# Will this change to a Trainium2 kernel pass its check?

The kernel runs 3 model parts in a row (commandr, nemotron, minicpmd) on the 8 cores of one Trainium2 chip. It is written with Tile and Bass and kept as a source tree under src/, which a build step joins into one file. The check builds it, runs it in the instruction-level simulator with the race detector on, and compares the outputs with a reference. The source before the change passes.

## The change

~~~diff
--- a/src/common/stream.py
+++ b/src/common/stream.py
@@ -1,13 +1,13 @@
 from concourse import mybir
 from src.common.base import BF, P
-SEMS = 16
+SEMS = 24
 PIECE = 4096
 AFTER = mybir.DependencyInfo(mybir.DependencyClass.Sync, mybir.DependencyReason.DATA)
 class Stream:
     def __init__(self, pg, size, depth):
         self.pg, self.size, self.depth = pg, size, depth
         self.sems = [pg.tc.alloc_semaphore(f"stream{i}") for i in range(SEMS)]
-        self.queue, self.open, self.head = [], [], 0
+        self.queue, self.open, self.head, self.count = [], [], 0, 0
         self.views, self.freed, self.sections, self.gate = {}, set(), [], None
     def add(self, loads):
         self.queue += loads
@@ -51,14 +51,16 @@
             _, a, b = src.shape
             step = max(1, PIECE // (2 * b))
             pieces += [(view[:, i : min(a, i + step), :], src[:, i : min(a, i + step), :]) for i in range(0, a, step)]
-        for i, (view, src) in enumerate(pieces):
-            self._start(f"load_{key}_{i}".replace(".", "_"), tile, view, src)
-    def _start(self, name, tile, view, src):
-        tc, sem, made = self.pg.tc, self.sems[len(self.sections) % SEMS], self.sections
-        with tc.tile_critical(name=name, done={(sem, 16): [tile]}) as section:
-            self.pg.nc.sync.dma_start(out=view, in_=src).then_inc(sem, 16)
-        if len(made) >= self.depth:
-            tc.add_manual_dep(section, made[-self.depth].name, AFTER, reason="pieces in flight")
+        tc, nc, made = self.pg.tc, self.pg.nc, self.sections
+        sems = [self.sems[(self.count + i) % SEMS] for i in range(len(pieces))]
+        self.count += len(pieces)
+        with tc.tile_critical(name=f"load_{key}".replace(".", "_"), done={(sem, 16): [tile] for sem in sems}) as section:
+            for i, (view, src) in enumerate(pieces):
+                if i >= self.depth:
+                    nc.sync.wait_ge(sems[i - self.depth], 16)
+                nc.sync.dma_start(out=view, in_=src).then_inc(sems[i], 16)
+        if len(made) > 1:
+            tc.add_manual_dep(section, made[-2].name, AFTER, reason="loads in flight")
         if self.gate is not None:
             tc.add_manual_dep(section, self.gate.ins.name, AFTER, reason="loads keep clear of an exchange")
         made.append(section)
~~~

## Review

The change replaces one critical section per piece with one section per load, and raises SEMS from 16 to 24. How does the whole of src/common/stream.py place tiles, count semaphores and order sections before the change?

~~~text
$ cat -n src/common/stream.py | sed -n '1,80p'
1	from concourse import mybir
2	from src.common.base import BF, P
3	SEMS = 16
4	PIECE = 4096
5	AFTER = mybir.DependencyInfo(mybir.DependencyClass.Sync, mybir.DependencyReason.DATA)
6	class Stream:
7	    def __init__(self, pg, size, depth):
8	        self.pg, self.size, self.depth = pg, size, depth
9	        self.sems = [pg.tc.alloc_semaphore(f"stream{i}") for i in range(SEMS)]
10	        self.queue, self.open, self.head = [], [], 0
11	        self.views, self.freed, self.sections, self.gate = {}, set(), [], None
12	    def add(self, loads):
13	        self.queue += loads
14	    def pace(self, depth):
15	        self.depth = depth
16	    def hold(self, wait):
17	        self.gate = wait
18	    def _fits(self, size):
19	        if not self.open:
20	            return 0
21	        tail = self.open[0][1]
22	        if self.head > tail:
23	            if self.head + size <= self.size:
24	                return self.head
25	            return 0 if size <= tail else None
26	        return self.head if self.head + size <= tail else None
27	    def pump(self):
28	        while self.queue:
29	            key, parts, *name = self.queue[0]
30	            size = -(-sum(2 * v.shape[1] * v.shape[2] for v in parts) // 32) * 32
31	            if name:
32	                slot = self.pg.sb(name[0], [P, size // 2])
33	            else:
34	                at = self._fits(size)
35	                if at is None:
36	                    return
37	                self.open.append((key, at, at + size))
38	                self.head = at + size
39	                slot = self.pg.arena.at("ring", at, [P, size // 2], BF, "w")
40	            self.queue.pop(0)
41	            views, first = [], 0
42	            for src in parts:
43	                p, a, b = src.shape
44	                views.append(slot[0:p, first : first + a * b].rearrange("p (a b) -> p a b", b=b))
45	                first += a * b
46	            self.fill(key, slot, list(zip(views, parts)))
47	            self.views[key] = views
48	    def fill(self, key, tile, copies):
49	        pieces = []
50	        for view, src in copies:
51	            _, a, b = src.shape
52	            step = max(1, PIECE // (2 * b))
53	            pieces += [(view[:, i : min(a, i + step), :], src[:, i : min(a, i + step), :]) for i in range(0, a, step)]
54	        for i, (view, src) in enumerate(pieces):
55	            self._start(f"load_{key}_{i}".replace(".", "_"), tile, view, src)
56	    def _start(self, name, tile, view, src):
57	        tc, sem, made = self.pg.tc, self.sems[len(self.sections) % SEMS], self.sections
58	        with tc.tile_critical(name=name, done={(sem, 16): [tile]}) as section:
59	            self.pg.nc.sync.dma_start(out=view, in_=src).then_inc(sem, 16)
60	        if len(made) >= self.depth:
61	            tc.add_manual_dep(section, made[-self.depth].name, AFTER, reason="pieces in flight")
62	        if self.gate is not None:
63	            tc.add_manual_dep(section, self.gate.ins.name, AFTER, reason="loads keep clear of an exchange")
64	        made.append(section)
65	    def ready(self, key):
66	        return key in self.views
67	    def take(self, key):
68	        self.pump()
69	        self.pg.spare.until(lambda: self.ready(key))
70	        return self.views[key]
71	    def done(self, key):
72	        self.freed.add(key)
73	        while self.open and self.open[0][0] in self.freed:
74	            self.open.pop(0)
75	        self.pump()
76	def k_tiles(w, k0, k1, n0, n1):
77	    return w[P * k0 : P * k1, n0:n1].rearrange("(k p) n -> p k n", p=P)
~~~

The lines show one semaphore per piece, chosen modulo 16, and a dependency on the section depth places back. Whether the changed wait_ge of 16 needs a fresh count is open, and other users of the section interface matter. Where in src/ are Stream, pace, hold, fill, alloc_semaphore and tile_critical used?

~~~text
$ grep -rnE 'Stream\(|\.pace\(|\.hold\(|\.fill\(|\.add\(|alloc_semaphore|tile_critical|\.sections|SEMS|PIECE|k_tiles\(' src
src/nemotron/layer.py:15:    pg.spare.fill(gaps[0])
src/nemotron/layer.py:17:    pg.spare.fill(gaps[1])
src/nemotron/layer.py:20:    pg.stream.hold(wait)
src/nemotron/layer.py:21:    pg.spare.fill(gaps[2])
src/nemotron/layer.py:33:        pg.spare.fill(2000)
src/nemotron/layer.py:38:    pg.stream.pace(4)
src/nemotron/layer.py:43:    pg.stream.pace(1)
src/nemotron/layer.py:50:    pg.stream.pace(4)
src/nemotron/layer.py:57:    pg.stream.pace(1)
src/nemotron/plan.py:41:    out = [("n.qkv", [k_tiles(w, 0, KT, 0, w.shape[1]) for w in (q, k, v)], "n_wqkv")]
src/nemotron/plan.py:42:    out.append(("n.o", [k_tiles(o, 0, HEADS, 0, o.shape[1])]))
src/nemotron/plan.py:43:    out += [(f"n.up{i}", [k_tiles(up, 0, KT, 384 * i, 384 * (i + 1))]) for i in range(FF // 384)]
src/nemotron/plan.py:44:    return out + [(f"n.down{c}", [k_tiles(down, 0, FF // 128, CHUNK * c, CHUNK * (c + 1))]) for c in range(CHUNKS)]
src/schedule.py:50:        pg.stream = Stream(pg, plan.RING, plan.DEPTH)
src/schedule.py:51:        pg.stream.add(plan.loads(ins))
src/commandr/norm.py:11:            pg.stream.fill(f"c.x{t}_{i}", x, [(x[:].unsqueeze(1), src.unsqueeze(1))])
src/commandr/plan.py:32:        out.append((f"c.qkv{k0 // GROUP}", [k_tiles(q, k0, k0 + GROUP, 0, P * HEADS), k_tiles(k, k0, k0 + GROUP, 0, P), k_tiles(v, k0, k0 + GROUP, 0, P)]))
src/commandr/plan.py:35:        out += [(f"c.{n}{j // 2}", [k_tiles(w, 0, KT, *cols)]) for n, w in (("gate", gate), ("up", up))]
src/commandr/plan.py:39:        out.append((f"c.out{c}", [k_tiles(o, 0, HEADS, *cols), k_tiles(down, 0, FT, *cols)]))
src/commandr/plan.py:40:        out += [(f"c.x{c}{t}", [k_tiles(x, t, t + 1, *cols)], "c_xr") for t in range(TILES)]
src/common/stream.py:3:SEMS = 16
src/common/stream.py:4:PIECE = 4096
src/common/stream.py:9:        self.sems = [pg.tc.alloc_semaphore(f"stream{i}") for i in range(SEMS)]
src/common/stream.py:11:        self.views, self.freed, self.sections, self.gate = {}, set(), [], None
src/common/stream.py:46:            self.fill(key, slot, list(zip(views, parts)))
src/common/stream.py:52:            step = max(1, PIECE // (2 * b))
src/common/stream.py:57:        tc, sem, made = self.pg.tc, self.sems[len(self.sections) % SEMS], self.sections
src/common/stream.py:58:        with tc.tile_critical(name=name, done={(sem, 16): [tile]}) as section:
src/common/stream.py:72:        self.freed.add(key)
src/common/stream.py:76:def k_tiles(w, k0, k1, n0, n1):
src/minicpmd/mix.py:14:    pg.stream.hold(meeting.gather((mixT[:], own[:], "R p f -> S p R f", {})))
src/minicpmd/mix.py:15:    pg.spare.fill(5000)
src/minicpmd/mix.py:25:    pg.stream.hold(meeting.gather((every[:], own[:], "R p f -> S p R f", {})))
src/minicpmd/mix.py:26:    pg.spare.fill(5000)
src/minicpmd/query.py:34:    pg.stream.hold(meeting.scatter((got[:], send[:], "R p S x -> S p R x", {})))
src/minicpmd/query.py:35:    pg.spare.fill(5000)
src/minicpmd/layer.py:11:    pg.spare.fill(6000)
src/minicpmd/layer.py:12:    pg.stream.hold(meeting.gather((y[:], first, "R i n -> S (R i) n", {})))
src/minicpmd/layer.py:21:    pg.stream.pace(3)
src/minicpmd/layer.py:24:    pg.stream.pace(1)
(52 lines in all)
~~~

The lines of stream.py do not show who clears a semaphore between two sections. Where does lib/concourse define tile_critical and its done argument?

~~~text
$ grep -rnE 'tile_critical|\bdone\b|def add_manual_dep|def alloc_semaphore' lib/concourse
(library or docs, not printed)
~~~

The grep of src/ shows fill called with loads and from src/commandr/norm.py line 11, and pace set to 1, 3 or 4. The lib/ grep pointed to lib/concourse/tile_rust.pyi lines 734 and 849. What do the lines from 835 on say about the done argument, the semaphore's reset, and a wait inside a body?

~~~text
$ cat -n lib/concourse/tile_rust.pyi | sed -n '835,912p'
(library or docs, not printed)
~~~

The earlier lib/ grep also pointed to lib/concourse/tile_rust.pyi lines 675 and 734. The clearing of a semaphore is still not shown by any read line. What do lines 662 to 741 say about what a manual dependency on a critical section waits for?

~~~text
$ cat -n lib/concourse/tile_rust.pyi | sed -n '662,741p'
(library or docs, not printed)
~~~

In lib/concourse/tile_rust.pyi the comment at lines 671 to 674 says that a Sync dependency waits for the named instruction to finish, with some exceptions, and that, where a section has no done=, the dependency should name not the section but an instruction that comes later, reads what the section wrote and runs in every case. The signature at line 849 gives done no description. Which page of docs/ describes done and the count of its semaphore?

~~~text
$ grep -rnE 'done ?=|done`|tile_critical' docs
(library or docs, not printed)
~~~

The grep pointed to docs/trainium-docs/programming-models/02-tile.md, its section on critical sections, which starts at line 116; it says that values count from the entry of a section. What exactly does it say of waits in the body, of shared semaphores and of one key's completion?

~~~text
$ cat -n docs/trainium-docs/programming-models/02-tile.md | sed -n '116,176p'
(library or docs, not printed)
~~~

The counts of pieces per load are also undecided, and they tell whether 24 semaphores repeat within one load. Which shapes does src/commandr/plan.py give?

~~~text
$ cat -n src/commandr/plan.py | sed -n '1,60p'
1	from src.common.base import P
2	from src.common.stream import k_tiles
3	from src.commandr.config import CHUNK, CHUNKS, FF, FT, HEADS, KT, TILES
4	BUFFERS = {
5	    "c_x": (4096, "c_norm", "c_norm", 6),
6	    "c_xh": (8192, "c_norm", "c_norm", 3),
7	    "c_stats": (192, "c_norm", "c_norm", 2),
8	    "c_small": (8, "c_norm", "c_norm", 24),
9	    "c_hT": (24576, "c_norm", "c_ffn"),
10	    "c_rows": (384, "c_norm", "c_norm", 2),
11	    "c_twice": (768, "c_norm", "c_norm", 2),
12	    "c_cos": (768, "c_norm", "c_ffn"),
13	    "c_sin": (768, "c_norm", "c_ffn"),
14	    "pair_swap": (256, "c_norm", "c_ffn"),
15	    "c_raw": (4608, "c_qkv", "c_ffn"),
16	    "c_qk": (3840, "c_ffn", "c_ffn"),
17	    "c_v": (768, "c_ffn", "c_ffn"),
18	    "c_glu_t": (1536, "c_ffn", "c_ffn", 2),
19	    "c_glu_a": (1536, "c_ffn", "c_ffn", 2),
20	    "c_mixT": (3072, "c_ffn", "n_qkv"),
21	    "c_hidT": (5376, "c_ffn", "n_qkv"),
22	    "c_part": (2048, "c_out", "n_qkv", 5),
23	    "c_xr": (2048, "c_ffn", "n_qkv", 4),
24	    "y0": (1024, "c_out", "end", 3),
25	}
26	BANKS = {"c_flip": (6, 7), "c_qkv": (0, 1, 2, 3, 4, 5), "c_ff": (6, 7, 0), "out_acc": (2, 3, 4, 5, 6, 7)}
27	GROUP = 8
28	def loads(ins):
29	    q, k, v, o, gate, up, down = (ins[f"commandr_w_{n}"] for n in ("q", "k", "v", "o", "gate", "up", "down"))
30	    out = []
31	    for k0 in range(0, KT, GROUP):
32	        out.append((f"c.qkv{k0 // GROUP}", [k_tiles(q, k0, k0 + GROUP, 0, P * HEADS), k_tiles(k, k0, k0 + GROUP, 0, P), k_tiles(v, k0, k0 + GROUP, 0, P)]))
33	    for j in range(0, FT, 2):
34	        cols = (P * j, min(FF, P * (j + 2)))
35	        out += [(f"c.{n}{j // 2}", [k_tiles(w, 0, KT, *cols)]) for n, w in (("gate", gate), ("up", up))]
36	    x = ins["commandr_x"]
37	    for c in range(CHUNKS):
38	        cols = (CHUNK * c, CHUNK * (c + 1))
39	        out.append((f"c.out{c}", [k_tiles(o, 0, HEADS, *cols), k_tiles(down, 0, FT, *cols)]))
40	        out += [(f"c.x{c}{t}", [k_tiles(x, t, t + 1, *cols)], "c_xr") for t in range(TILES)]
41	    return out
~~~

The grep of src/ also pointed to src/nemotron/plan.py lines 41 to 44, with q, k and v in one load. Which shapes do those loads have, and so how many pieces?

~~~text
$ cat -n src/nemotron/plan.py | sed -n '1,50p'
1	from src.common.stream import k_tiles
2	from src.nemotron.config import CHUNK, CHUNKS, FF, HEADS, KT
3	BUFFERS = {
4	    "n_wqkv": (30720, "c_out", "n_qkv"),
5	    "n_rows": (256, "c_norm", "c_ffn", 4),
6	    "n_cos": (384, "c_qkv", "n_qkv"),
7	    "n_sin": (384, "c_qkv", "n_qkv"),
8	    "n_token": (768, "c_qkv", "c_ffn"),
9	    "n_diag": (512, "c_qkv", "c_ffn"),
10	    "n_own": (8, "c_qkv", "c_ffn", 2),
11	    "n_mask0": (256, "c_qkv", "n_qkv"),
12	    "n_mask1": (128, "c_qkv", "n_qkv"),
13	    "n_swap": (256, "c_qkv", "n_qkv"),
14	    "n_h_own": (1152, "n_qkv", "n_up", 2),
15	    "n_hT": (9216, "n_qkv", "n_up"),
16	    "n_raw": (1920, "n_qkv", "n_qkv"),
17	    "n_qk": (1536, "n_qkv", "n_qkv"),
18	    "n_v": (256, "n_qkv", "n_qkv", 2),
19	    "n_mixT": (1152, "n_qkv", "n_out"),
20	    "n_part": (2048, "n_out", "n_out", 4),
21	    "n_d": (768, "n_out", "m_att", 4),
22	    "n_x1": (1536, "n_out", "m_att", 2),
23	    "n_hi": (768, "n_out", "n_down"),
24	    "n_lo": (768, "n_out", "n_down"),
25	    "n_hl": (6144, "n_out", "n_down"),
26	    "n_pos": (768, "n_up", "n_up", 3),
27	    "n_hidT": (3456, "n_up", "m_att"),
28	    "n_first": (1536, "n_down", "n_down"),
29	    "n_rest": (2048, "n_down", "m_att", 3),
30	    "y1": (768, "n_down", "end", 2),
31	    "y1_first": (6144, "n_down", "m_entry"),
32	}
33	BANKS = {
34	    "n_qkv": (4, 5, 6, 7, 0),
35	    "up_acc": (2, 3, 4, 5),
36	    "n_first": (0,),
37	    "rest_acc": (6, 7),
38	}
39	def loads(ins):
40	    q, k, v, o, up, down = (ins[f"nemotron_w_{n}"] for n in ("q", "k", "v", "o", "up", "down"))
41	    out = [("n.qkv", [k_tiles(w, 0, KT, 0, w.shape[1]) for w in (q, k, v)], "n_wqkv")]
42	    out.append(("n.o", [k_tiles(o, 0, HEADS, 0, o.shape[1])]))
43	    out += [(f"n.up{i}", [k_tiles(up, 0, KT, 384 * i, 384 * (i + 1))]) for i in range(FF // 384)]
44	    return out + [(f"n.down{c}", [k_tiles(down, 0, FF // 128, CHUNK * c, CHUNK * (c + 1))]) for c in range(CHUNKS)]
~~~

Lines 147 to 161 of 02-tile.md close own waits (entry count is added) and shared semaphores between sections, but the compile ends where Tile is able to count that the body's increments differ from the highest value listed for a semaphore, as with a repeat of a semaphore in one body. Ring bytes, semaphore supply and load sizes stay open. Do any loads reach 25 pieces, and how does arena.at place and name tensors?

~~~text
$ grep -rnE 'k_tiles\(|^(KT|HEADS|FF|FT|CHUNK|CHUNKS|TILES|D|DM|DIM|P|HIDDEN|WIDTH|RING|DEPTH|KV|[A-Z_, ]+) ?= |rearrange\("\(k p\)|"(m_w|m\.)|out.*\(f?"m\.|stream\.pace|alloc_sbuf_tensor_at' src
src/nemotron/down.py:4:MATMUL_NS = 265
src/nemotron/config.py:1:D, KT = 3072, 24
src/nemotron/config.py:2:HEADS, E = 3, 128
src/nemotron/config.py:3:FF, FT = 1152, 9
src/nemotron/config.py:4:EPS, SCALE = 1e-5, 0.088388348
src/nemotron/config.py:5:HALF = 32
src/nemotron/config.py:6:CHUNK, CHUNKS = 1024, 3
src/nemotron/config.py:7:T = 192
src/nemotron/config.py:8:BLOCKS = ((0, 128), (128, 192))
src/nemotron/config.py:9:FIRST = 32
src/nemotron/layer.py:38:    pg.stream.pace(4)
src/nemotron/layer.py:43:    pg.stream.pace(1)
src/nemotron/layer.py:50:    pg.stream.pace(4)
src/nemotron/layer.py:57:    pg.stream.pace(1)
src/nemotron/plan.py:3:BUFFERS = {
src/nemotron/plan.py:33:BANKS = {
src/nemotron/plan.py:41:    out = [("n.qkv", [k_tiles(w, 0, KT, 0, w.shape[1]) for w in (q, k, v)], "n_wqkv")]
src/nemotron/plan.py:42:    out.append(("n.o", [k_tiles(o, 0, HEADS, 0, o.shape[1])]))
src/nemotron/plan.py:43:    out += [(f"n.up{i}", [k_tiles(up, 0, KT, 384 * i, 384 * (i + 1))]) for i in range(FF // 384)]
src/nemotron/plan.py:44:    return out + [(f"n.down{c}", [k_tiles(down, 0, FF // 128, CHUNK * c, CHUNK * (c + 1))]) for c in range(CHUNKS)]
src/nemotron/out.py:3:ROWS = "R (i S) (q f) -> S (i q) f"
src/commandr/norm.py:4:HALVES = 2
src/commandr/config.py:1:T, D = 384, 4096
src/commandr/config.py:2:TILES, KT = 3, 32
src/commandr/config.py:3:HEADS, E = 4, 128
src/commandr/config.py:4:FF, FT = 896, 7
src/commandr/config.py:5:EPS, SCALE = 1e-5, 0.088388348
src/commandr/config.py:6:CHUNK, CHUNKS = 1024, 4
src/commandr/layer.py:6:EARLY = ((0, (0, 1, 2)), (1, (0, 1, 2)), (2, (0, 1)))
src/commandr/layer.py:7:LATE = ((2, (2,)), (3, (0, 1, 2)))
src/commandr/plan.py:4:BUFFERS = {
src/commandr/plan.py:26:BANKS = {"c_flip": (6, 7), "c_qkv": (0, 1, 2, 3, 4, 5), "c_ff": (6, 7, 0), "out_acc": (2, 3, 4, 5, 6, 7)}
src/commandr/plan.py:27:GROUP = 8
src/commandr/plan.py:32:        out.append((f"c.qkv{k0 // GROUP}", [k_tiles(q, k0, k0 + GROUP, 0, P * HEADS), k_tiles(k, k0, k0 + GROUP, 0, P), k_tiles(v, k0, k0 + GROUP, 0, P)]))
src/commandr/plan.py:35:        out += [(f"c.{n}{j // 2}", [k_tiles(w, 0, KT, *cols)]) for n, w in (("gate", gate), ("up", up))]
src/commandr/plan.py:39:        out.append((f"c.out{c}", [k_tiles(o, 0, HEADS, *cols), k_tiles(down, 0, FT, *cols)]))
src/commandr/plan.py:40:        out += [(f"c.x{c}{t}", [k_tiles(x, t, t + 1, *cols)], "c_xr") for t in range(TILES)]
src/commandr/out.py:4:MATMUL_NS = 265
src/common/tokens.py:3:RUNS = ((0, 4, 0), (32, 12, 4), (128, 8, 16), (192, 8, 24), (256, 16, 32))
src/common/tokens.py:4:PLACES = 24
(113 lines in all)
~~~

The list was cut at 40 of 113 lines and shows neither the minicpmd folder nor arena.at, so neither part is answered. It gave KT 32 with GROUP 8 for commandr, KT 24 for nemotron. What shapes do the remaining loads in src/minicpmd have, for the count against 24 semaphores?

~~~text
$ grep -rnE 'rearrange\(.*p|^[A-Z][A-Z_, ]* = |out \+?= |out\.append|return out|loads|stream' src/minicpmd
src/minicpmd/mix.py:4:    nc, (w,) = pg.nc, pg.stream.take("m.uv")
src/minicpmd/mix.py:11:    pg.stream.done("m.uv")
src/minicpmd/mix.py:13:    nc.vector.tensor_copy(out=own[:], in_=acc[:].rearrange("p a b -> p (a b)"))
src/minicpmd/mix.py:14:    pg.stream.hold(meeting.gather((mixT[:], own[:], "R p f -> S p R f", {})))
src/minicpmd/mix.py:16:    nc.vector.tensor_copy(out=left[:].rearrange("p a (r b) -> p a r b", r=8), in_=mixT[:].rearrange("p r (a b) -> p a r b", b=MINE))
src/minicpmd/mix.py:19:    nc, acc, (w,) = pg.nc, pg.bank("m_acc"), pg.stream.take("m.o")
src/minicpmd/mix.py:22:    pg.stream.done("m.o")
src/minicpmd/mix.py:25:    pg.stream.hold(meeting.gather((every[:], own[:], "R p f -> S p R f", {})))
src/minicpmd/mix.py:27:    return every[:].rearrange("p r f -> p (r f)")
src/minicpmd/query.py:4:WIDTH = 48
src/minicpmd/query.py:6:    nc, acc, (w,) = pg.nc, pg.bank("m_acc"), pg.stream.take("m.q")
src/minicpmd/query.py:10:    pg.stream.done("m.q")
src/minicpmd/query.py:20:    nc.vector.tensor_tensor(out=q[0:HEAD], in0=acc[0:HEAD, 0 : B * HEADS].rearrange("p (h b) -> p h b", b=B), in1=s, op=ALU.mult)
src/minicpmd/query.py:27:        rhs = q[ROWS].rearrange("p h (s b) -> p h s b", b=MINE)[:, :, :, b]
src/minicpmd/query.py:31:        src = big[:, B * HEADS * half : B * HEADS * (half + 1)].rearrange("p (h s b) -> p s h b", s=8, b=MINE)
src/minicpmd/query.py:32:        pg.evac.copy(out=send[:, :, n * half : n * (half + 1)].rearrange("p s (h b) -> p s h b", b=MINE), in_=src)
src/minicpmd/query.py:33:    nc.vector.tensor_copy(out=send[:, :, 2 * n : 2 * n + HEADS], in_=rot[:, 0 : 8 * HEADS].rearrange("p (h s) -> p s h", s=8))
src/minicpmd/query.py:34:    pg.stream.hold(meeting.scatter((got[:], send[:], "R p S x -> S p R x", {})))
src/minicpmd/query.py:37:        src = got[:, :, n * half : n * (half + 1)].rearrange("p r (h b) -> p b r h", b=MINE)
src/minicpmd/query.py:38:        pg.evac.copy(out=lat[:, half, :, 0:ALL_HEADS].rearrange("p b (r h) -> p b r h", r=8), in_=src)
src/minicpmd/query.py:41:        pg.evac.copy(out=rots[rows, b, 0:ALL_HEADS].rearrange("p (r h) -> p r h", r=8), in_=got[rows, :, 2 * n : 2 * n + HEADS])
src/minicpmd/latents.py:3:FLIP_NS = 110
src/minicpmd/latents.py:11:        (lat,) = pg.stream.take(f"m.lat{b}")
src/minicpmd/latents.py:19:        pg.stream.done(f"m.lat{b}")
src/minicpmd/latents.py:20:    *rot, uk = pg.stream.take("m.rot")
src/minicpmd/latents.py:27:            nc.tensor.transpose(out=f[:, P * s : P * (s + 1)], in_=rows[:, s0 + s].rearrange("p b r -> p (b r)"), identity=ident)
src/minicpmd/latents.py:34:        pg.evac.copy(out=ukT[:, :, P * half : P * (half + 1)], in_=f[0:NOPE, 0 : P * HEADS].rearrange("p (h c) -> p h c", c=P))
src/minicpmd/latents.py:36:    pg.stream.done("m.rot")
src/minicpmd/config.py:1:D, KT = 2560, 20
src/minicpmd/config.py:2:B, S, C, R = 32, 2048, 256, 32
src/minicpmd/config.py:3:MINE, HEADS, ALL_HEADS = 4, 5, 40
src/minicpmd/config.py:4:NOPE, HEAD = 64, 96
src/minicpmd/config.py:5:ST = S // 128
src/minicpmd/config.py:6:FF, OUT = 800, 320
src/minicpmd/config.py:7:FF_TILES = [(n, min(128, FF - n)) for n in range(0, FF, 128)]
src/minicpmd/config.py:8:EPS, SCALE = 1e-6, 0.102062073
src/minicpmd/layer.py:12:    pg.stream.hold(meeting.gather((y[:], first, "R i n -> S (R i) n", {})))
src/minicpmd/layer.py:21:    pg.stream.pace(3)
src/minicpmd/layer.py:24:    pg.stream.pace(1)
src/minicpmd/tables.py:4:HALF = R // 2
(72 lines in all)
~~~

The lines gave KT 20 and FF 800 but no load list, which is printed elsewhere or was cut at 40 lines. Open hazards are a load of over 24 pieces (refusal), ring bytes placed by hand, gate order and supply of semaphores. What are the m. loads, RING, DEPTH and arena.at?

~~~text
$ grep -rnE '\(f?"m\.[a-z{}]+[^"]*", ?\[|RING =|DEPTH =|RING,|def at\(|alloc_sbuf_tensor|SBTensor|def loads|w_gate|m_gate|minicpmd_[a-z_]*|out\.append\(\(f?"m|def rows|def sb\(|alloc_semaphore' src
src/main.py:5:def tile_stack_commandr_nemotron_minicpmd_kernel(tc, ins, outs):
src/nemotron/layer.py:25:    def at(b):
src/nemotron/plan.py:39:def loads(ins):
src/schedule.py:14:from src.minicpmd import tables as minicpmd_tables
src/schedule.py:35:        self.rows = (nemotron_tables.load(self.pg), minicpmd_tables.load(self.pg))
src/schedule.py:41:        minicpmd_tables.prepare(self.pg, self.rows[1])
src/schedule.py:50:        pg.stream = Stream(pg, plan.RING, plan.DEPTH)
src/commandr/plan.py:28:def loads(ins):
src/common/base.py:13:    def sb(self, name, shape, dtype=BF):
src/common/arena.py:36:    def sb(self, name, shape, dtype):
src/common/arena.py:39:    def at(self, name, offset, shape, dtype, label):
src/common/stream.py:9:        self.sems = [pg.tc.alloc_semaphore(f"stream{i}") for i in range(SEMS)]
src/minicpmd/layer.py:8:    nc, g_a, g_m = pg.nc, pg.const["minicpmd_g_a"], pg.const["minicpmd_g_m"]
src/minicpmd/tables.py:10:        src, row, each = ins[f"minicpmd_{name}"], pg.sb("m_row", [1, R]), pg.sb("m_angles", [MINE, HALF])
src/minicpmd/tables.py:16:    nc.gpsimd.dma_start(out=pg.kept["m_gain_c"][:], in_=ins["minicpmd_g_c"][:].unsqueeze(0).to_broadcast([MINE, C]))
src/minicpmd/plan.py:63:    return [(f"{name}{b}", [ins["minicpmd_lat_past"][b].rearrange("(p s) c -> p s c", p=128)]) for b in range(MINE)]
src/minicpmd/plan.py:65:    rot = [ins["minicpmd_rot_past"][b].rearrange("(p s) c -> p s c", p=128) for b in range(MINE)]
src/minicpmd/plan.py:66:    return cache(ins, "m.lat") + [("m.rot", [*rot, ins["minicpmd_w_uk"].rearrange("(k p) h e -> p k (h e)", p=128)])]
src/minicpmd/plan.py:67:def loads(ins):
src/minicpmd/plan.py:68:    q, kv, o, gate, up, down = (ins[f"minicpmd_w_{n}"] for n in ("q", "kv", "o", "gate", "up", "down"))
src/minicpmd/plan.py:69:    uv = ins["minicpmd_w_uv"].rearrange("(k p) h e -> p k (h e)", p=128)
src/minicpmd/plan.py:70:    out = [("m.kv", [k_tiles(kv, 0, KT, 0, C + R)]), ("m.q", [k_tiles(q, 0, KT, 0, q.shape[1])])]
src/minicpmd/plan.py:71:    out += cache(ins, "m.again") + [("m.uv", [uv]), ("m.o", [k_tiles(o, 0, KT, 0, OUT)])]
src/minicpmd/plan.py:73:        out += [(f"m.{n}{i}", [k_tiles(w, 0, KT, n0, n1)]) for n, w in (("gate", gate), ("up", up))]
src/minicpmd/plan.py:75:    return out + [(f"m.down{g}", [k_tiles(down, 0, full, 640 * g, 640 * (g + 1)), down[128 * full : FF, 640 * g : 640 * (g + 1)].unsqueeze(1)]) for g in range(4)]
src/plan.py:5:RING = 104 * 1024
src/plan.py:6:DEPTH = 4
src/plan.py:9:    "ring": (RING, *ALL),
src/plan.py:39:def loads(ins):
src/plan.py:44:    names = (("commandr_g_a", "nemotron_g_a", "nemotron_b_a", "nemotron_g_m", "nemotron_b_m"), ("minicpmd_g_a", "minicpmd_g_m"))
src/shards.py:8:    "commandr_w_gate": COLS,
src/shards.py:17:    "minicpmd_w_q": COLS,
src/shards.py:18:    "minicpmd_lat_past": (ALL, None, None),
src/shards.py:19:    "minicpmd_rot_past": (ALL, None, None),
src/shards.py:20:    "minicpmd_w_uk": (None, ALL, None),
src/shards.py:21:    "minicpmd_w_o": COLS,
src/shards.py:22:    "minicpmd_w_gate": COLS,
src/shards.py:23:    "minicpmd_w_up": COLS,
src/shards.py:24:    "minicpmd_w_down": ROWS,
~~~

The last lines gave RING 104 * 1024, DEPTH 4 and the m. loads; m.gate column bounds and the body of arena.at were not shown. Even an 800-column m.gate has 20 tiles at 2 per piece, 10 pieces, below 24. Placement by arena.at and semaphore supply stay open, with placement unchanged. Does the changed kernel pass the check?

## Verdict

1. Each load becomes one section instead of one per piece. Inside it, SP waits for the DMA depth places back; a section also waits for the section two back.
2. Repeated semaphore in one body: it would add 32 where 16 is listed (02-tile.md line 161). Piece sizes from stream.py line 52 give n.qkv, 30720 bytes per partition, likely 9 pieces, and m.gate at most 20 / 2 = 10. The loads read stay below 24. Closed on those shapes.
3. Semaphore listed in done by several sections: the entry count is added to the body's own wait_ge, and an increment waits for the previous section's count (line 157). Closed.
4. Early read: a tile listed under more than one key counts as done once every one of those values is reached (line 147), so a reader waits for every piece. Closed.
5. Overwrite of ring bytes: Tile makes body instructions wait for earlier work on their tensors (line 153). Slot, offsets and done() are unchanged. The body of arena.at was not read, so aliasing there is open, weighed as low.
6. Deadlock: the wait_ge follows its own DMA on the same SP queue, and both manual dependencies name earlier traced work. A c_xr load is one tile and one piece. Slot order was not read fully: open, likely harmless.
7. Semaphore supply for 8 more was not read: open, low.
8. The repeated semaphore weighed most and does not occur. Likely passes.

Forecast: passes.

## The check

~~~text
tile_stack_commandr_nemotron_minicpmd.py: 47 modules, 1595 lines
Relative error of output 0 in the simulator: 4.643e-03
Relative error of output 1 in the simulator: 8.159e-03
Relative error of output 2 in the simulator: 9.229e-03
1 passed
~~~

## What the pass rests on

The check passed, with relative errors 4.643e-03, 8.159e-03 and 9.229e-03. Safety seems to rest most on the tile standing under the semaphore of each piece in done, since one section now carries many DMAs. If the tile is listed under the first piece's semaphore alone, with the counts kept, how does the check end?

In _start's successor in src/common/stream.py the done dict lists the tile under the semaphore of each piece, and 02-tile.md line 147 says that a tile is finished when all its keys are reached. This makes a reader wait for every DMA of the load. The patch keeps all keys, so counts and the body's waits stand, but lists the tile under the first piece alone. A matmul on a weight tile should then start while later pieces are still being written, an unordered write and read.

~~~diff
--- a/src/common/stream.py
+++ b/src/common/stream.py
@@ -54,7 +54,7 @@
         tc, nc, made = self.pg.tc, self.pg.nc, self.sections
         sems = [self.sems[(self.count + i) % SEMS] for i in range(len(pieces))]
         self.count += len(pieces)
-        with tc.tile_critical(name=f"load_{key}".replace(".", "_"), done={(sem, 16): [tile] for sem in sems}) as section:
+        with tc.tile_critical(name=f"load_{key}".replace(".", "_"), done={(sem, 16): [tile] if sem is sems[0] else [] for sem in sems}) as section:
             for i, (view, src) in enumerate(pieces):
                 if i >= self.depth:
                     nc.sync.wait_ge(sems[i - self.depth], 16)
~~~

The build should go through, and the simulator's race detector should stop the run with a data race (RaceCondition) between the DMA write of a later piece and a reader of the same loaded tile.

~~~text
tile_stack_commandr_nemotron_minicpmd.py: 47 modules, 1595 lines
E   concourse.bass_interp.WorkerRaceCondition: Worker process crashed during simulation: 1 (exit code 1), 2 (exit code 1), 3 (exit code 1), 4 (exit code 1), 5 (exit code 1), 6 (exit code 1), 7 (exit code 1), 8 (exit code 1)
E   Worker 1 raised bass_rust.RaceCondition: Single-core race (core 0)
E   READ(w_206) without proper synchronization with prior op WRITE(w_206) that updates stream8 to 16, but this READ only waited on stream8 >= 0. The prior op is SDMA packets on HWDGE queue of SP (qSPDynamicHW) engines 0,1,2,3,4,5,6,7,8,9,10,11,12,13,14,15 (#8 on engine 0).
E   Prior Instruction I-211 :  SP DMACopy out=[dt.bfloat16@w_206_set+4096:[[6144, 128], [128, 8], [1, 128]]] in=[dt.bfloat16@commandr_w_k_set:[[128, 128], [16384, 8], [1, 128]]] queue=qSPDynamicHW mode=Copy oob_is_err=True cce_op=AluOpType.bypass single_packet=False ant_dge_precooked=True  update:S[stream8]+=16 layer=timed_kernel
E   Current Instruction I-7325 :  PE Ldweights in=[dt.bfloat16@w_206_set+4096:[[6144, 128], [1, 128]]] tile_size=(128, 128) tile_position=(0, 0)  layer=timed_kernel
E   Prior WRITE AP: PhysicalAccessPattern(ap=[[6144, 128], [128, 8], [1, 128]], offset=4096, dtype=dt.bfloat16, dynamic_ap_info=None, memref='w_206', memsetref='w_206_set', shape_register=None, bass_ap=None)
E   Current READ AP: PhysicalAccessPattern(ap=[[6144, 128], [1, 128]], offset=4096, dtype=dt.bfloat16, dynamic_ap_info=None, memref='w_206', memsetref='w_206_set', shape_register=None, bass_ap=None)
E   Shadow view of prior WRITE:98
E   Shadow view of current READ:219
E   Prior Instruction Traceback:
E     File "test_sim_stack_commandr_nemotron_minicpmd.py", line 1161, in test_tile_stack_commandr_nemotron_minicpmd
E       _rtest()
E     File "test_sim_stack_commandr_nemotron_minicpmd.py", line 867, in test_tile_stack_commandr_nemotron_minicpmd
E       _ret = tile_stack_commandr_nemotron_minicpmd_kernel(tc, ins, outs)
E     File "src/main.py:6, in tile_stack_commandr_nemotron_minicpmd_kernel
E       schedule__run(tc, ins, outs)
E     File "src/schedule.py:67, in schedule__run
E       y0, meeting = commandr_layer__run(pg, tables, tables.late, next_hidden)
E     File "src/commandr/layer.py:22, in commandr_layer__run
E       pg.stream.pump()
E     File "src/common/stream.py:46, in pump
E       self.fill(key, slot, list(zip(views, parts)))
E     File "src/common/stream.py:61, in fill
E       nc.sync.dma_start(out=view, in_=src).then_inc(sems[i], 16)
E   Current Instruction Traceback:
E     File "test_sim_stack_commandr_nemotron_minicpmd.py", line 1161, in test_tile_stack_commandr_nemotron_minicpmd
E       _rtest()
E     File "test_sim_stack_commandr_nemotron_minicpmd.py", line 867, in test_tile_stack_commandr_nemotron_minicpmd
E       _ret = tile_stack_commandr_nemotron_minicpmd_kernel(tc, ins, outs)
E     File "src/main.py:6, in tile_stack_commandr_nemotron_minicpmd_kernel
E       schedule__run(tc, ins, outs)
E     File "src/schedule.py:67, in schedule__run
E       y0, meeting = commandr_layer__run(pg, tables, tables.late, next_hidden)
E     File "src/commandr/layer.py:28, in commandr_layer__run
E       raw = commandr_qkv__project(pg, hT, commandr_norm__flip(pg, hT, xh, pg.const["commandr_g_a"]))
E     File "src/commandr/qkv.py:15, in commandr_qkv__project
E       pg.nc.tensor.matmul(out=acc[:, 0:commandr_config__T], lhsT=w, rhs=hT[:, k, :], start=k == 0, stop=k == commandr_config__KT - 1)
E   caused by RuntimeError: in instruction I-7325: OpDebugInfo(OpDebugInfoData { op_name: None, tensorizer_id: None, filename: Some("tile_stack_commandr_nemotron_minicpmd.py"), lineno: Some(804), bass_funcname: Some("commandr_qkv__project"), kernel_name: Some("test_tile_stack_commandr_nemotron_minicpmd:timed_kernel"), 
E   (The other workers' errors are in this exception's `raised`, and on stderr.)
1 failed
~~~

## Why

In src/common/stream.py the changed fill starts all DMAs of a load in one section and lists the load's tile in done under the semaphore of each piece. By 02-tile.md, such a tile counts as finished only after each of its listed values has been reached. The probe kept the keys but listed the tile under the first piece's semaphore alone. Its run ended in a RaceCondition on w_206: a PE Ldweights had waited only on stream8 >= 0, while the SP DMA of commandr_w_k raises stream8 to 16. The runs do not isolate the body's wait_ge, the dependency on made[-2], the gate or the 24 semaphores. In these runs, loads held with the tile listed under every piece's semaphore, and a load of several pieces raced with it listed under the first alone.

Read before the verdict: src/common/stream.py:1-80, lib/concourse/tile_rust.pyi:835-912, lib/concourse/tile_rust.pyi:662-741, docs/trainium-docs/programming-models/02-tile.md:116-176, src/commandr/plan.py:1-60, src/nemotron/plan.py:1-50.
